# Will this change to a Trainium2 kernel pass its check?

The kernel runs 3 model parts in a row (glmedge, zamba, falcon3) on the 8 cores of one Trainium2 chip. It is written with Tile and Bass and kept as a source tree under src/, which a build step joins into one file. The check builds it, runs it in the instruction-level simulator with the race detector on, and compares the outputs with a reference. The source before the change passes.

## The change

~~~diff
--- a/src/common/partial.py
+++ b/src/common/partial.py
@@ -1,8 +1,8 @@
 from src.common import exchange, matmul
-def groups(k, n, b, banks, weights, features, sems):
+def groups(k, n, b, span, banks, weights, features, sems):
     pe, act, dve = sems
     message = k.t.m_part[:, n % 2]
-    for q in range(4):
+    for q in span:
         i = 4 * b + q
         ps, before = k.bank[banks[i % len(banks)]], i - len(banks)
         if before >= 0:
--- a/src/glmedge/down.py
+++ b/src/glmedge/down.py
@@ -1,18 +1,19 @@
 from src.common import exchange, norm, outputs, partial, stream, vectors
 from src.common.types import AF, OP
 from src.glmedge import plan
-def project(k, b):
+def project(k, b, span):
     t, s = k.t, k.s
-    if b == 0:
+    if (b, span[0]) == (0, 0):
         for i in range(3):
             k.pe.wait_ge(s.full[plan.WD[i]], plan.FULL_WD[i])
         k.pe.wait_ge(s.ffn_dve, 21)
     weights = lambda j: stream.view(k, plan.WD[j // 2], 2, 2048)[:, j % 2, :]
     features = [t.hid[:, j, b * 128:(b + 1) * 128] for j in range(6)]
-    partial.groups(k, b, b, (0, 1, 2, 3), weights, features, (s.down_pe, s.down_act, s.down_dve))
-    k.pool.wait_ge(s.down_act, 2 * b + 2)
-    k.pool.wait_ge(s.down_dve, 2 * b + 2)
-    exchange.send(k, exchange.PART, b, t.m_part[:, b % 2, :, 0:256], s.part_sent[b % 2])
+    partial.groups(k, b, b, span, (0, 1, 2, 3), weights, features, (s.down_pe, s.down_act, s.down_dve))
+    if span[-1] == 3:
+        k.pool.wait_ge(s.down_act, 2 * b + 2)
+        k.pool.wait_ge(s.down_dve, 2 * b + 2)
+        exchange.send(k, exchange.PART, b, t.m_part[:, b % 2, :, 0:256], s.part_sent[b % 2])
 def add(k, b):
     t, s, cols, ps = k.t, k.s, slice(b * 128, (b + 1) * 128), k.bank[6 + b % 2]
     k.pe.wait_ge(s.recv[exchange.PART][b], 16)
@@ -39,7 +40,8 @@
     k.pool.wait_ge(s.x2_dve, 3 * b + 3)
     exchange.send(k, exchange.X2, b, k.t.m_x2[:, b, :], s.sent)
 def store(k, b):
-    k.pe.wait_ge(k.s.bc_act, 7 + b)
+    k.pe.wait_ge(k.s.bc_act, (7, 7, 9)[b])
+    k.pe.wait_ge(k.s.out_act, b)
     k.pe.wait_ge(k.s.x2_dve, 3 * b + 1)
     outputs.turn(k, 0, b, k.t.x2, k.bank[5][:])
     outputs.send(k, 0, b)
--- a/src/schedule.py
+++ b/src/schedule.py
@@ -9,6 +9,7 @@
 from src.zamba import loads as zloads
 from src.zamba import oproj as zoproj
 from src.zamba import prep as zprep
+FRONT, REAR = (0, 1), (2, 3)
 def start(k):
     vectors.gain(k)
     for b in range(3):
@@ -16,7 +17,7 @@
     vectors.angles(k)
     stream.emit(k, loads.first(k))
     vectors.load(k)
-    stream.emit(k, loads.rest(k) + zloads.loads(k) + floads.loads(k) + zloads.last(k) + floads.last(k))
+    stream.emit(k, loads.rest(k) + zloads.early(k) + zloads.gate(k) + floads.loads(k) + floads.last(k))
     k.act.preload_act_table_set(norm.TABLE)
     consts.emit(k)
     prep.gain(k)
@@ -75,32 +76,36 @@
         ffn.project(k, j)
         ffn.activate(k, j)
     zprep.emit(k)
-    for b in range(3):
-        down.project(k, b)
-        if b > 0:
-            down.add(k, b - 1)
-            if b > 1:
-                down.hand_over(k, 0)
+    down.project(k, 0, FRONT + REAR)
+    down.project(k, 1, FRONT + REAR)
+    down.add(k, 0)
+    down.project(k, 2, FRONT)
+    down.hand_over(k, 0)
+    down.project(k, 2, REAR)
+    down.add(k, 1)
 def zamba_front(k):
     project.statistics(k, 0)
-    project.project(k, 0)
+    project.project(k, 0, 0)
+    down.hand_over(k, 1)
+    project.project(k, 0, 1)
     dt.project(k, 0)
     down.add(k, 2)
     down.tell(k)
     project.spread(k, 0)
     project.scale(k, 0)
-    down.hand_over(k, 1)
-    down.store(k, 0)
     project.statistics(k, 1)
+    project.project(k, 1, 0)
     down.hand_over(k, 2)
-    project.project(k, 1)
+    for b in range(2):
+        down.store(k, b)
+    project.project(k, 1, 1)
     dt.project(k, 1)
     project.spread(k, 1)
     project.scale(k, 1)
-    down.store(k, 1)
     zprep.factors(k)
     project.statistics(k, 2)
-    project.project(k, 2)
+    project.project(k, 2, 0)
+    project.project(k, 2, 1)
     dt.project(k, 2)
     dt.softplus(k)
     project.spread(k, 2)
@@ -112,72 +117,74 @@
     dt.turn(k)
     for i in range(4, 6):
         conv.convolve(k, i)
-    project.gate(k, 0, 0)
-    project.gate(k, 0, 1)
     link.products(k)
-def zamba_back(k):
+    for part in range(2):
+        project.gate(k, 0, part)
     for r in range(3):
         link.values(k, r)
+def zamba_back(k):
+    turn = lambda *which: [keys.turn(k, i) for i in which]
     for g in range(2):
         scan.fade(k, 0, g, 0)
-        keys.turn(k, g)
     project.gate_silu(k, 0)
     project.gate(k, 1, 0)
     scan.mix(k, 0, 0)
     scan.mix(k, 0, 1)
     gate.emit(k, 0)
-    for b in range(3):
-        outputs.arrived(k, 0, b)
     scan.fade(k, 1, 0, 0)
     scan.fade(k, 1, 0, 1)
-    keys.turn(k, 2)
+    turn(0, 1)
+    zoproj.project(k, 0, FRONT)
+    gate.sums(k, 0)
+    zoproj.project(k, 0, REAR)
+    for b in range(3):
+        outputs.arrived(k, 0, b)
+    scan.fade(k, 1, 1, 0)
+    turn(2)
+    scan.fade(k, 1, 1, 1)
+    turn(3)
     project.gate(k, 1, 1)
-    scan.fade(k, 1, 1, 0)
-    keys.turn(k, 3)
-    gate.sums(k, 0)
-    zoproj.project(k, 0)
-    scan.fade(k, 1, 1, 1)
     project.gate_silu(k, 1)
-    project.gate(k, 2, 0)
     scan.mix(k, 1, 0)
     scan.mix(k, 1, 1)
     gate.emit(k, 1)
-    keys.turn(k, 4)
-    keys.turn(k, 5)
+    project.gate(k, 2, 0)
+    turn(4, 5)
+    zoproj.add(k, 0)
     for r in range(3):
         scan.fade(k, 2, 0, r)
-        keys.turn(k, 6 + r)
+        turn(6 + r)
+    tokens.emit(k)
+    zoproj.project(k, 1, FRONT)
+    gate.sums(k, 1)
+    zoproj.project(k, 1, REAR)
+    zoproj.store(k, 0)
+    turn(9, 10)
     project.gate(k, 2, 1)
-    gate.sums(k, 1)
-    zoproj.project(k, 1)
     project.gate_silu(k, 2)
-    for b in range(9, 13):
-        keys.turn(k, b)
-    zoproj.add(k, 0)
+    turn(11, 12)
     scan.mix(k, 2, 0)
-    for b in range(13, 16):
-        keys.turn(k, b)
-    tokens.emit(k)
-    zoproj.store(k, 0)
+    turn(13, 14, 15)
+    fqkv.statistics(k)
+    fqkv.project(k)
+    fqkv.rotate(k)
     for r in range(3):
         scan.fade(k, 2, 1, r)
     scan.mix(k, 2, 1)
     gate.emit(k, 2)
-    fqkv.statistics(k)
-    fqkv.project(k)
-    fqkv.rotate(k)
-    gate.sums(k, 2)
-    zoproj.project(k, 2)
     attend.scores(k)
     attend.softmax(k)
     zoproj.add(k, 1)
+    zoproj.project(k, 2, FRONT)
+    gate.sums(k, 2)
+    attend.turn(k)
+    zoproj.project(k, 2, REAR)
+    attend.mix(k)
+    foproj.project(k)
     zoproj.store(k, 1)
-    attend.turn(k)
-    attend.mix(k)
-    zoproj.add(k, 2)
-    foproj.project(k)
     for b in range(2):
         outputs.arrived(k, 1, b)
+    zoproj.add(k, 2)
     zoproj.store(k, 2)
     final.emit(k)
 def run(tc, ins, outs):
--- a/src/zamba/loads.py
+++ b/src/zamba/loads.py
@@ -1,22 +1,23 @@
 import concourse.bass as bass
 from src.common import exchange, stream
 from src.zamba import plan
-def loads(k):
+def _halves(k, slots, of, free):
+    out = []
+    for i, slot in enumerate(slots):
+        to = stream.view(k, slot, 8, 512)
+        out.append((slot, free[i], [(to[:, a:a + 4, :], of[:, 8 * i + a:8 * i + a + 4, :]) for a in (0, 4)]))
+    return out
+def early(k):
     s = k.s
     u, pair = k.ins["zamba_w_u"].rearrange("(k p) c -> p k c", p=128), k.pid // 2
     to = stream.view(k, plan.PG, 16, 128)
     out = [(plan.PG, (s.oproj_pe, 3), [(to[:, :, 64 * i:64 * i + 64], u[:, :, bass.ds(pair * 64 + c, 64)]) for i, c in enumerate((4096, 4352))])]
-    wide = ((plan.V, u[:, :, bass.ds(k.pid * 512, 512)], ((s.qkv_pe, 3), (s.ffn_pe, 3))),
-            (plan.Z, k.ins["zamba_w_z"].rearrange("(k p) c -> p k c", p=128), ((s.recv[exchange.X2][2], 16), None)))
-    for slots, of, free in wide:
-        for i, slot in enumerate(slots):
-            to = stream.view(k, slot, 8, 512)
-            out.append((slot, free[i], [(to[:, a:a + 4, :], of[:, 8 * i + a:8 * i + a + 4, :]) for a in (0, 4)]))
-    return out
-def last(k):
-    of, out = k.ins["zamba_w_o"].rearrange("(j p) c -> p j c", p=128), []
+    out += _halves(k, plan.V, u[:, :, bass.ds(k.pid * 512, 512)], ((s.qkv_pe, 3), (s.ffn_pe, 3)))
+    of = k.ins["zamba_w_o"].rearrange("(j p) c -> p j c", p=128)
     for i, slot in enumerate(plan.O):
         to = stream.view(k, slot, 2, 2048)
-        out.append((slot, None, [(to[:, j], of[:, 2 * i + j]) for j in range(2)]))
+        out.append((slot, (s.ffn_pe, (7, 11)[i]), [(to[:, j], of[:, 2 * i + j]) for j in range(2)]))
     return out
+def gate(k):
+    return _halves(k, plan.Z, k.ins["zamba_w_z"].rearrange("(k p) c -> p k c", p=128), ((k.s.recv[exchange.X2][2], 16), None))
 
--- a/src/zamba/oproj.py
+++ b/src/zamba/oproj.py
@@ -1,15 +1,17 @@
 from src.common import exchange, norm, outputs, partial, stream
 from src.common.types import OP
 from src.zamba import plan
-def project(k, b):
+def project(k, b, span):
     t, s = k.t, k.s
-    if b == 0:
+    if (b, span[0]) == (0, 0):
         for slot in plan.O:
             k.pe.wait_ge(s.full[slot], plan.FULL)
         k.pe.wait_ge(s.lk_act, 3)
     k.pe.wait_ge(s.gt_dve, 4 * b + 4)
     weights = lambda j: stream.view(k, plan.O[j // 2], 2, 2048)[:, j % 2, :]
-    partial.groups(k, 3 + b, b, (6, 7), weights, [t.mg[:, b % 2, j, :] for j in range(4)], (s.zo_pe, s.zo_act, s.zo_dve))
+    partial.groups(k, 3 + b, b, span, (6, 7), weights, [t.mg[:, b % 2, j, :] for j in range(4)], (s.zo_pe, s.zo_act, s.zo_dve))
+    if span[-1] < 3:
+        return
     if b == 0:
         k.pool.wait_ge(s.credit[1], 16)
     k.pool.wait_ge(s.zo_act, 2 * b + 2)
--- a/src/zamba/project.py
+++ b/src/zamba/project.py
@@ -5,27 +5,29 @@
     return stream.view(k, slots[c // 8], 8, 512)[:, c % 8, cols]
 def _x(k, c, b):
     return exchange.place(k, exchange.X2, b)[:, c // 2, c % 2 * 128:c % 2 * 128 + 128]
-def project(k, b):
+def project(k, b, part):
     s = k.s
-    if b == 0:
-        for slot in (plan.PG, *plan.V):
-            k.pe.wait_ge(s.full[slot], plan.FULL)
-        k.pe.wait_ge(s.down_act, 6)
-        k.pe.wait_ge(s.down_dve, 6)
-    elif b == 2:
-        k.pe.wait_ge(s.zu_dve, 2)
-    k.pe.wait_ge(s.recv[exchange.X2][b], 16)
-    for j in range(4):
+    if part == 0:
+        if b == 0:
+            for slot in (plan.PG, *plan.V):
+                k.pe.wait_ge(s.full[slot], plan.FULL)
+            k.pe.wait_ge(s.down_act, 6)
+            k.pe.wait_ge(s.down_dve, 6)
+        elif b == 2:
+            k.pe.wait_ge(s.zu_dve, 2)
+        k.pe.wait_ge(s.recv[exchange.X2][b], 16)
+    for j in (2 * part, 2 * part + 1):
         matmul.run(k, k.bank[b % 2][:, j * 128:(j + 1) * 128], [(_weights(k, plan.V, c, slice(j * 128, j * 128 + 128)), _x(k, c, b)) for c in range(16)])
-    w = stream.view(k, plan.PG, 16, 128)
-    matmul.run(k, k.bank[2 + b % 2][:, 0:128], [(w[:, c, :], _x(k, c, b)) for c in range(16)]).then_inc(s.zp_pe, 1)
+    if part:
+        w = stream.view(k, plan.PG, 16, 128)
+        matmul.run(k, k.bank[2 + b % 2][:, 0:128], [(w[:, c, :], _x(k, c, b)) for c in range(16)]).then_inc(s.zp_pe, 1)
 def statistics(k, b):
     k.act.wait_ge(k.s.recv[exchange.X2][b], 16)
     k.act.preload_act_table_set(norm.TABLE)
     norm.gathered(k, 6 + b, exchange.sums(k, exchange.X2, b), 2048, k.t.eps5)
 def spread(k, b):
     if b > 0:
-        k.pe.wait_ge(k.s.out_act, b)
+        k.pe.wait_ge(k.s.out_act, 2)
     norm.spread(k, 6 + b, 5, 18 + 3 * b)
 def scale(k, b):
     t, s, cols = k.t, k.s, slice(4 + b * 128, 132 + b * 128)
~~~

## Review

The change reorders sends, splits projections into halves and moves weight loads earlier in the queue. In which order does the unchanged src/schedule.py issue the phases up to the zamba front?

~~~text
$ cat -n src/schedule.py | sed -n '1,80p'
1	from src.common import consts, norm, outputs, stream, vectors
2	from src.common.kernel import Kernel
3	from src.glmedge import attention, down, ffn, loads, oproj, prep, qkv
4	from src.falcon3 import attend, final, keys, tokens
5	from src.falcon3 import loads as floads
6	from src.falcon3 import oproj as foproj
7	from src.falcon3 import qkv as fqkv
8	from src.zamba import conv, dt, gate, link, project, scan
9	from src.zamba import loads as zloads
10	from src.zamba import oproj as zoproj
11	from src.zamba import prep as zprep
12	def start(k):
13	    vectors.gain(k)
14	    for b in range(3):
15	        prep.fetch(k, b)
16	    vectors.angles(k)
17	    stream.emit(k, loads.first(k))
18	    vectors.load(k)
19	    stream.emit(k, loads.rest(k) + zloads.loads(k) + floads.loads(k) + zloads.last(k) + floads.last(k))
20	    k.act.preload_act_table_set(norm.TABLE)
21	    consts.emit(k)
22	    prep.gain(k)
23	def glmedge(k):
24	    prep.warm(k, 24)
25	    for b in range(3):
26	        prep.transpose(k, b)
27	        prep.statistics(k, b)
28	    prep.double(k)
29	    prep.turn_tables(k)
30	    norm.spread(k, 0, 5, 6, 3)
31	    prep.scale_tables(k)
32	    prep.warm(k, 40)
33	    qkv.project(k, 0, 0)
34	    qkv.project(k, 0, 1)
35	    qkv.values(k, 0)
36	    qkv.project(k, 1, 0)
37	    qkv.rotate(k, 0)
38	    qkv.project(k, 1, 1)
39	    qkv.values(k, 1)
40	    attention.scores(k, 0)
41	    attention.softmax(k, 0)
42	    prep.own(k)
43	    qkv.project(k, 2, 0)
44	    qkv.rotate(k, 1)
45	    attention.transpose(k, 0)
46	    qkv.project(k, 2, 1)
47	    attention.scores(k, 1)
48	    attention.mix(k, 0)
49	    attention.softmax(k, 1)
50	    qkv.rotate(k, 2)
51	    qkv.values(k, 2)
52	    attention.scores(k, 2)
53	    attention.transpose(k, 1)
54	    attention.mix(k, 1)
55	    attention.softmax(k, 2)
56	    attention.transpose(k, 2)
57	    attention.mix(k, 2)
58	    for b in range(3):
59	        oproj.project(k, b)
60	        oproj.residual(k, b)
61	        if b > 0:
62	            oproj.hand_over(k, b - 1)
63	    oproj.hand_over(k, 2)
64	    oproj.tell(k)
65	    ffn.statistics(k, 0)
66	    ffn.project_block(k, 0)
67	    ffn.spread(k, 0)
68	    ffn.activate_block(k, 0)
69	    for b in (1, 2):
70	        ffn.statistics(k, b)
71	        ffn.project_block(k, b)
72	        ffn.spread(k, b)
73	        ffn.activate_block(k, b)
74	    for j in range(2, 6):
75	        ffn.project(k, j)
76	        ffn.activate(k, j)
77	    zprep.emit(k)
78	    for b in range(3):
79	        down.project(k, b)
80	        if b > 0:
~~~

The old order is one down.project per block after ffn.activate of pieces 2 to 5 and zprep.emit. How does the unchanged schedule go on, from line 80 to line 159?

~~~text
$ cat -n src/schedule.py | sed -n '80,159p'
80	        if b > 0:
81	            down.add(k, b - 1)
82	            if b > 1:
83	                down.hand_over(k, 0)
84	def zamba_front(k):
85	    project.statistics(k, 0)
86	    project.project(k, 0)
87	    dt.project(k, 0)
88	    down.add(k, 2)
89	    down.tell(k)
90	    project.spread(k, 0)
91	    project.scale(k, 0)
92	    down.hand_over(k, 1)
93	    down.store(k, 0)
94	    project.statistics(k, 1)
95	    down.hand_over(k, 2)
96	    project.project(k, 1)
97	    dt.project(k, 1)
98	    project.spread(k, 1)
99	    project.scale(k, 1)
100	    down.store(k, 1)
101	    zprep.factors(k)
102	    project.statistics(k, 2)
103	    project.project(k, 2)
104	    dt.project(k, 2)
105	    dt.softplus(k)
106	    project.spread(k, 2)
107	    project.scale(k, 2)
108	    down.store(k, 2)
109	    dt.run(k)
110	    for i in range(4):
111	        conv.convolve(k, i)
112	    dt.turn(k)
113	    for i in range(4, 6):
114	        conv.convolve(k, i)
115	    project.gate(k, 0, 0)
116	    project.gate(k, 0, 1)
117	    link.products(k)
118	def zamba_back(k):
119	    for r in range(3):
120	        link.values(k, r)
121	    for g in range(2):
122	        scan.fade(k, 0, g, 0)
123	        keys.turn(k, g)
124	    project.gate_silu(k, 0)
125	    project.gate(k, 1, 0)
126	    scan.mix(k, 0, 0)
127	    scan.mix(k, 0, 1)
128	    gate.emit(k, 0)
129	    for b in range(3):
130	        outputs.arrived(k, 0, b)
131	    scan.fade(k, 1, 0, 0)
132	    scan.fade(k, 1, 0, 1)
133	    keys.turn(k, 2)
134	    project.gate(k, 1, 1)
135	    scan.fade(k, 1, 1, 0)
136	    keys.turn(k, 3)
137	    gate.sums(k, 0)
138	    zoproj.project(k, 0)
139	    scan.fade(k, 1, 1, 1)
140	    project.gate_silu(k, 1)
141	    project.gate(k, 2, 0)
142	    scan.mix(k, 1, 0)
143	    scan.mix(k, 1, 1)
144	    gate.emit(k, 1)
145	    keys.turn(k, 4)
146	    keys.turn(k, 5)
147	    for r in range(3):
148	        scan.fade(k, 2, 0, r)
149	        keys.turn(k, 6 + r)
150	    project.gate(k, 2, 1)
151	    gate.sums(k, 1)
152	    zoproj.project(k, 1)
153	    project.gate_silu(k, 2)
154	    for b in range(9, 13):
155	        keys.turn(k, b)
156	    zoproj.add(k, 0)
157	    scan.mix(k, 2, 0)
158	    for b in range(13, 16):
159	        keys.turn(k, b)
~~~

Which slots and counts does the zamba plan file define for the weights?

~~~text
$ grep -rnE . src/zamba/plan.py
1:from src.common.types import BF16, F32
2:PLAN = [
3:    ("diag", "scratch", 0, [128, 5, 4, 128], BF16), ("zs", "scratch", 0, [128, 512], F32), ("sz", "scratch", 2048, [128, 2, 512], BF16),
4:    ("skipv", "scratch", 4096, [128, 512], BF16),
5:    ("u", "scratch", 5120, [128, 5, 388], BF16), ("pz", "scratch", 5120, [128, 4, 512], BF16),
6:    ("uT", "scratch", 9216, [128, 4, 384], BF16), ("pg", "scratch", 12288, [64, 2, 384], BF16), ("link", "scratch", 13824, [128, 3, 384], BF16),
7:    ("vd", "scratch", 16128, [128, 3, 512], BF16), ("ez", "scratch", 19200, [128, 2, 512], BF16),
8:    ("ga", "state", 0, [128, 512], BF16), ("gg", "state", 1024, [128, 512], BF16), ("gq", "state", 2048, [128, 4, 128], BF16),
9:    ("zy", "state", 3072, [128, 2, 128], F32), ("nrun", "state", 4096, [128, 384], BF16), ("th", "state", 4864, [128, 512], BF16),
10:    ("dx", "state", 5888, [128, 3, 8], F32), ("dl", "state", 5984, [128, 3, 8], F32), ("dt", "state", 6080, [128, 3, 8], F32),
11:    ("dh", "state", 6176, [128, 3, 8], F32), ("da", "state", 6272, [128, 3, 8], F32), ("dr", "state", 6368, [128, 3, 8], F32),
12:    ("split", "state", 6464, [128, 2, 3, 24], BF16), ("ea", "state", 6752, [128, 8], F32), ("skip", "state", 6784, [128, 4], BF16),
13:    ("go", "state", 6816, [128, 4], BF16), ("run", "state", 6848, [128, 384], BF16),
14:    ("mg", "message", 0, [128, 2, 4, 128], BF16),
15:    ("x3", "message", 12928, [128, 2, 384], BF16),
16:]
17:PG, V, Z, O = 2, (1, 3), (4, 5), (6, 7)
18:FULL = 64
~~~

Zamba O uses slots 6 and 7, with FULL 64. Which earlier weights hold slots 6 and 7?

~~~text
$ grep -rnE . src/glmedge/plan.py
1:from src.common.types import BF16, F32
2:SCALE = 0.088388348
3:PLAN = [
4:    ("x", "gather", 12384, [128, 3, 2048], BF16), ("xg", "gather", 24768, [128, 16, 384], BF16),
5:    ("xT", "state", 0, [128, 2, 384], BF16), ("xTg", "state", 1536, [128, 2, 384], F32), ("x1", "state", 4608, [128, 2, 384], F32),
6:    ("x2", "state", 7680, [128, 2, 384], BF16), ("hid", "message", 12928, [128, 6, 384], BF16),
7:    ("p", "keys", 0, [128, 6, 384], BF16), ("pT", "keys", 4608, [128, 2, 3, 384], BF16), ("junk", "keys", 9216, [128, 2048], BF16),
8:    ("cosd", "keys", 13312, [128, 3, 128], BF16), ("sind", "keys", 14080, [128, 3, 128], BF16), ("stat", "keys", 14848, [128, 4, 6], F32),
9:    ("cosT", "scratch", 0, [128, 384], F32), ("sinT", "scratch", 1536, [128, 384], F32), ("raw", "scratch", 3072, [128, 2, 3, 128], BF16),
10:    ("ra", "scratch", 5632, [128, 3, 128], F32), ("rb", "scratch", 7168, [128, 3, 128], F32), ("rot", "scratch", 8704, [128, 3, 384], BF16),
11:    ("v", "scratch", 11008, [128, 3, 128], BF16),
12:    ("gs", "scratch", 0, [128, 2, 384], F32), ("us", "scratch", 3072, [128, 2, 384], F32), ("silu", "scratch", 6144, [128, 2, 384], F32),
13:    ("sq", "scratch", 11776, [128, 2, 2, 128], BF16),
14:]
15:WKV, WQ, WO, WGU, WD = 0, 1, 2, 3, (9, 10, 0)
16:FULL_WD = (32, 32, 64)
~~~

When slots 6 and 7 fall free depends on the ffn. Which matmuls read which slots, and where is ffn_pe incremented?

~~~text
$ grep -rnE . src/glmedge/ffn.py
1:from src.common import exchange, matmul, norm, stream
2:from src.common.types import AF, OP
3:from src.glmedge import plan
4:BLOCK_BANKS = (4, 6, 7)
5:BANKS = {2: (0, 1), 3: (2, 3), 4: (4, 6), 5: (0, 1)}
6:def _x(k, c, b):
7:    return exchange.place(k, exchange.X1, b)[:, c // 2, c % 2 * 128:c % 2 * 128 + 128]
8:def statistics(k, b):
9:    k.act.wait_ge(k.s.recv[exchange.X1][b], 16)
10:    k.act.preload_act_table_set(norm.TABLE)
11:    norm.gathered(k, 3 + b, exchange.sums(k, exchange.X1, b), 2048, k.t.eps6)
12:def spread(k, b):
13:    k.pe.wait_ge(k.s.own_act, 2)
14:    norm.spread(k, 3 + b, 5, 3 * b + 9)
15:def project_block(k, b):
16:    s = k.s
17:    if b == 0:
18:        k.pe.wait_ge(s.full[plan.WGU], 32)
19:        k.pe.wait_ge(s.full[plan.WGU + 1], 32)
20:        k.pe.wait_ge(s.att_act, 6)
21:    k.pe.wait_ge(s.recv[exchange.X1][b], 16)
22:    for up in range(2):
23:        w = stream.view(k, plan.WGU + up, 16, 256)
24:        for j in range(2):
25:            pairs = [(w[:, c, j * 128:(j + 1) * 128], _x(k, c, b)) for c in range(16)]
26:            last = matmul.run(k, k.bank[BLOCK_BANKS[b]][:, (2 * up + j) * 128:(2 * up + j + 1) * 128], pairs)
27:    last.then_inc(s.ffn_pe, 1)
28:def project(k, j):
29:    s = k.s
30:    if j == 2:
31:        k.pe.wait_ge(s.att_mix, 3)
32:    elif j == 3:
33:        k.pe.wait_ge(s.ss_dve, 3)
34:    else:
35:        k.pe.wait_ge(s.ffn_dve, {4: 5, 5: 11}[j])
36:    for up in range(2):
37:        if j % 2 == 0:
38:            k.pe.wait_ge(s.full[plan.WGU + j + up], 32)
39:        w, ps = stream.view(k, plan.WGU + j // 2 * 2 + up, 16, 256)[:, :, j % 2 * 128:j % 2 * 128 + 128], k.bank[BANKS[j][up]]
40:        for b in range(3):
(64 lines in all)
~~~

How does the old back half end, and how does run join the phases?

~~~text
$ cat -n src/schedule.py | sed -n '158,215p'
158	    for b in range(13, 16):
159	        keys.turn(k, b)
160	    tokens.emit(k)
161	    zoproj.store(k, 0)
162	    for r in range(3):
163	        scan.fade(k, 2, 1, r)
164	    scan.mix(k, 2, 1)
165	    gate.emit(k, 2)
166	    fqkv.statistics(k)
167	    fqkv.project(k)
168	    fqkv.rotate(k)
169	    gate.sums(k, 2)
170	    zoproj.project(k, 2)
171	    attend.scores(k)
172	    attend.softmax(k)
173	    zoproj.add(k, 1)
174	    zoproj.store(k, 1)
175	    attend.turn(k)
176	    attend.mix(k)
177	    zoproj.add(k, 2)
178	    foproj.project(k)
179	    for b in range(2):
180	        outputs.arrived(k, 1, b)
181	    zoproj.store(k, 2)
182	    final.emit(k)
183	def run(tc, ins, outs):
184	    k = Kernel(tc, ins, outs)
185	    k.stage = outputs.staging(k)
186	    done = {}
187	    with tc.tile_critical(name="stack", done=done):
188	        start(k)
189	        glmedge(k)
190	        zamba_front(k)
191	        zamba_back(k)
192	        finish(k)
193	        done.update(outputs.done(k))
194	    outputs.store(k)
195	def finish(k):
196	    s = k.s
197	    outputs.arrived(k, 1, 2)
198	    k.pool.wait_ge(s.y_sent, 96)
199	    k.pool.wait_ge(s.told, 32)
200	    for sent in s.part_sent:
201	        k.pool.wait_ge(sent, 48)
202	    k.pool.wait_ge(s.sent, 16 * 11)
~~~

Slot 6 is WGU+3 and slot 7 is WGU+4, read in ffn.project at line 39. How does src/common/norm.py order gathered, spread, partial and attach on banks and counts?

~~~text
$ grep -rnE . src/common/norm.py
1:from src.common.types import AF, F32
2:TABLE = "natural_log_exp_and_others"
3:PLAN = [
4:    ("ss", "state", 13824, [128, 12], F32), ("rs", "state", 13888, [128, 12], F32), ("eight", "state", 13952, [128, 8], F32),
5:    ("bc", "state", 9216, [128, 6, 128], F32),
6:]
7:def gathered(k, n, parts, width, eps):
8:    k.act.wait_ge(k.s.norm_act, 3 * n - 3)
9:    k.act.activation(k.t.eight[:], parts, AF.Copy, accum_out=k.t.ss[:, n:n + 1]).then_inc(k.s.norm_act, 1)
10:    root(k, slice(n, n + 1), width, eps, 3 * n - 2)
11:def root(k, cols, width, eps, before):
12:    t, s = k.t, k.s
13:    k.act.wait_ge(s.norm_act, before)
14:    k.act.activation(t.rs[:, cols], t.ss[:, cols], AF.Ln, bias=eps[:], scale=1.0 / width).then_inc(s.norm_act, 1)
15:    k.act.wait_ge(s.norm_act, before + 1)
16:    k.act.activation(t.rs[:, cols], t.rs[:, cols], AF.Exp, scale=-0.5).then_inc(s.norm_act, 1)
17:def spread(k, n, bank, ready, count=1, first=0):
18:    t, s, ps = k.t, k.s, k.bank[bank][:, first:first + 128 * count]
19:    k.pe.wait_ge(s.norm_act, ready)
20:    k.pe.wait_ge(s.bc_act, n)
21:    for i in range(count):
22:        last = k.pe.matmul(ps[:, i * 128:(i + 1) * 128], t.rs[:, n + i:n + i + 1].to_broadcast([128, 128]), t.identf[:], start=True, stop=True)
23:    last.then_inc(s.norm_pe, count)
24:    k.act.wait_ge(s.norm_pe, n + count)
25:    k.act.copy(t.bc[:, n % 6:n % 6 + count, :], ps.rearrange("p (i t) -> p i t", i=count)).then_inc(s.bc_act, count)
26:def partial(k, squares, out, last=True):
27:    blocks = squares.shape[1]
28:    for m in range(blocks):
29:        ins = k.pe.matmul(out, squares[:, m, :], k.t.ones[:, 0:1], start=m == 0, stop=m == blocks - 1)
30:    if last:
31:        ins.then_inc(k.s.ss_pe, 1)
32:def attach(k, count, ps, message):
33:    k.dve.wait_ge(k.s.ss_pe, count)
34:    k.dve.tensor_copy(message.bitcast(F32), ps).then_inc(k.s.ss_dve, 1)
~~~

What do outputs.turn, send, arrived and store wait for, and which counts do they use?

~~~text
$ grep -rnE . src/common/outputs.py
1:from src.common.types import BF16, I32
2:PLAN = [("nat", "state", 12288, [128, 3, 256], BF16)]
3:def staging(k):
4:    return [[k.nc.dram_tensor(f"y{i}_{b}", [128, 2048], BF16, addr_space="Shared") for b in range(3)] for i in range(2)]
5:def turn(k, i, b, own, ps):
6:    half = ps.bitcast(BF16)
7:    for m in range(2):
8:        last = k.pe.transpose(half[:, m * 128:(m + 1) * 128], own[:, m, b * 128:(b + 1) * 128], k.t.ident[:])
9:    last.then_inc(k.s.out_pe, 1)
10:    k.act.wait_ge(k.s.out_pe, 3 * i + b + 1)
11:    if i == 1:
12:        k.act.wait_ge(k.s.y_sent, 48)
13:    k.act.copy(k.t.nat[:, b, :], half[:, 0:256]).then_inc(k.s.out_act, 1)
14:def send(k, i, b):
15:    k.pool.wait_ge(k.s.out_act, 3 * i + b + 1)
16:    k.pool.remote_dma_broadcast_einops(k.stage[i][b][:, :].bitcast(I32), k.t.nat[:, b, :].bitcast(I32), remote_sem=k.s.y_here[3 * i + b], local_sem=k.s.y_sent, repeat="R p c -> S p (R c)")
17:def arrived(k, i, b):
18:    k.pool.wait_ge(k.s.y_here[3 * i + b], 32)
19:    k.pool.engine_nop().then_inc(k.s.y_done[3 * i + b], 1)
20:def store(k):
21:    for i in range(2):
22:        for b in range(3):
23:            k.sp.dma_start(out=k.outs[i][b * 128:(b + 1) * 128, :], in_=k.stage[i][b][:, :])
24:    k.sp.dma_start(out=k.outs[2][:, :], in_=k.t.yo[:])
25:def done(k):
26:    s = k.s
27:    out = {(s.y_done[3 * i + b], 1): [k.stage[i][b][:, :]] for i in range(2) for b in range(3)}
28:    out[(s.yo_done, 2)] = [k.t.yo[:]]
29:    rest = [t[:] for t in k.placed if t.name != k.t.yo.name] + [b[:] for b in k.bank]
30:    for engine, sem in ((k.pe, s.end_pe), (k.act, s.end_act), (k.dve, s.end_dve), (k.pool, s.end_pool)):
31:        engine.drain().then_inc(sem, 1)
32:        out[(sem, 1)] = rest
33:    return out
~~~

Halves of zoproj now enclose gate.sums. Which banks and counts do gate.emit and gate.sums use in src/zamba/gate.py?

~~~text
$ grep -rnE . src/zamba/gate.py
1:from src.common import norm
2:from src.common.types import AF, F32, OP
3:def emit(k, b):
4:    t, s, cols = k.t, k.s, slice(b * 128, (b + 1) * 128)
5:    four = lambda a: a.rearrange("p (j t) -> p j t", j=4)
6:    wide = lambda a: a.unsqueeze(2).to_broadcast([128, 4, 128])
7:    k.dve.wait_ge(s.zc_dve, 26)
8:    k.dve.wait_ge(s.cv_pe, 6)
9:    k.dve.wait_ge(s.gt_dve, 4 * b)
10:    k.dve.tensor_tensor(out=four(t.skipv[:]), in0=t.uT[:, :, cols], in1=wide(t.skip[:]), op=OP.mult).then_inc(s.gt_dve, 1)
11:    k.dve.wait_ge(s.mx_pe, 2 * b + 2)
12:    k.dve.wait_ge(s.gt_dve, 4 * b + 1)
13:    k.dve.tensor_tensor(out=t.ga[:], in0=k.bank[4][:], in1=t.skipv[:], op=OP.add).then_inc(s.gt_dve, 1)
14:    k.dve.wait_ge(s.gt_dve, 4 * b + 2)
15:    k.dve.wait_ge(s.z_dve, 2 * b + 2)
16:    k.dve.wait_ge(s.gt_act, b)
17:    k.dve.tensor_tensor(out=t.gg[:], in0=t.ga[:], in1=t.sz[:, b % 2, :], op=OP.mult).then_inc(s.gt_dve, 1)
18:    k.dve.wait_ge(s.gt_dve, 4 * b + 3)
19:    if b == 0:
20:        k.dve.wait_ge(s.sent, 16 * 9)
21:    elif b == 2:
22:        k.dve.wait_ge(s.zo_pe, 4)
23:    k.dve.tensor_tensor(out=t.mg[:, b % 2], in0=four(t.gg[:]), in1=wide(t.go[:]), op=OP.mult).then_inc(s.gt_dve, 1)
24:    k.act.wait_ge(s.gt_dve, 4 * b + 3)
25:    k.act.wait_ge(s.ss_pe, 6 + b)
26:    k.act.activation(t.gq[:].rearrange("p j t -> p (j t)"), t.gg[:], AF.Square, scale=0.5).then_inc(s.gt_act, 1)
27:def sums(k, b):
28:    s, ps = k.s, k.bank[5][:, 384 + b:385 + b]
29:    k.pe.wait_ge(s.gt_act, b + 1)
30:    if b == 0:
31:        k.pe.wait_ge(s.bc_act, 9)
32:        k.pe.wait_ge(s.out_act, 3)
33:    norm.partial(k, k.t.gq[:], ps)
34:    k.dve.wait_ge(s.ss_pe, 7 + b)
35:    k.dve.wait_ge(s.part_sent[(3 + b) % 2], 16 * ((3 + b) // 2))
36:    k.dve.tensor_copy(k.t.m_part[:, (3 + b) % 2, :, 256:258].bitcast(F32), ps.unsqueeze(1).to_broadcast([128, 8, 1])).then_inc(s.ss_dve, 1)
~~~

The back half's output projection moves relative to keys, tokens and outputs. What do zoproj add and store wait for in src/zamba/oproj.py?

~~~text
$ grep -rnE . src/zamba/oproj.py
1:from src.common import exchange, norm, outputs, partial, stream
2:from src.common.types import OP
3:from src.zamba import plan
4:def project(k, b):
5:    t, s = k.t, k.s
6:    if b == 0:
7:        for slot in plan.O:
8:            k.pe.wait_ge(s.full[slot], plan.FULL)
9:        k.pe.wait_ge(s.lk_act, 3)
10:    k.pe.wait_ge(s.gt_dve, 4 * b + 4)
11:    weights = lambda j: stream.view(k, plan.O[j // 2], 2, 2048)[:, j % 2, :]
12:    partial.groups(k, 3 + b, b, (6, 7), weights, [t.mg[:, b % 2, j, :] for j in range(4)], (s.zo_pe, s.zo_act, s.zo_dve))
13:    if b == 0:
14:        k.pool.wait_ge(s.credit[1], 16)
15:    k.pool.wait_ge(s.zo_act, 2 * b + 2)
16:    k.pool.wait_ge(s.zo_dve, 2 * b + 2)
17:    k.pool.wait_ge(s.ss_dve, 7 + b)
18:    exchange.send(k, exchange.ZPART, b, t.m_part[:, (3 + b) % 2], s.part_sent[(3 + b) % 2])
19:def add(k, b):
20:    t, s, cols, ps = k.t, k.s, slice(b * 128, (b + 1) * 128), k.bank[5]
21:    k.act.wait_ge(s.recv[exchange.ZPART][b], 16)
22:    k.act.preload_act_table_set(norm.TABLE)
23:    norm.gathered(k, 9 + b, exchange.sums(k, exchange.ZPART, b), 4096, t.eps5)
24:    k.pe.wait_ge(s.recv[exchange.ZPART][b], 16)
25:    k.pe.wait_ge(s.ss_dve, min(8 + b, 9))
26:    k.pe.wait_ge(s.out_act, 3 + b)
27:    partial.add(k, exchange.ZPART, b, ps[:, 0:256]).then_inc(s.za_pe, 1)
28:    norm.spread(k, 9 + b, 5, 27 + 3 * b, first=256)
29:    k.dve.wait_ge(s.bc_act, 10 + b)
30:    k.dve.wait_ge(s.x3_dve, 2 * b)
31:    k.dve.tensor_tensor(out=t.zy[:], in0=ps[:, 0:256].rearrange("p (m t) -> p m t", m=2), in1=t.bc[:, 3 + b, :].unsqueeze(1).to_broadcast([128, 2, 128]), op=OP.mult).then_inc(s.x3_dve, 1)
32:    k.dve.wait_ge(s.x3_dve, 2 * b + 1)
33:    k.dve.tensor_tensor(out=t.x3[:, :, cols], in0=t.zy[:], in1=t.x2[:, :, cols], op=OP.add).then_inc(s.x3_dve, 1)
34:def store(k, b):
35:    k.pe.wait_ge(k.s.x3_dve, 2 * b + 2)
36:    outputs.turn(k, 1, b, k.t.x3, k.bank[5][:])
37:    outputs.send(k, 1, b)
~~~

The hazards are O loads into slots 6 and 7, bank 5 between spreads and stores, and the ss_dve 8 and 9 waits at src/zamba/oproj.py line 25. Gate.sums(1) now follows zoproj.add(0). Who increments or waits on ss_dve anywhere in src/?

~~~text
$ grep -rnE 'ss_dve|norm\.attach|attach\(' src
src/common/norm.py:32:def attach(k, count, ps, message):
src/common/norm.py:34:    k.dve.tensor_copy(message.bitcast(F32), ps).then_inc(k.s.ss_dve, 1)
src/common/sems.py:8:    oproj_pe oproj_dve oproj_act ss_pe ss_dve
src/zamba/gate.py:36:    k.dve.tensor_copy(k.t.m_part[:, (3 + b) % 2, :, 256:258].bitcast(F32), ps.unsqueeze(1).to_broadcast([128, 8, 1])).then_inc(s.ss_dve, 1)
src/zamba/conv.py:5:    k.pe.wait_ge(s.ss_dve, 6)
src/zamba/oproj.py:17:    k.pool.wait_ge(s.ss_dve, 7 + b)
src/zamba/oproj.py:25:    k.pe.wait_ge(s.ss_dve, min(8 + b, 9))
src/glmedge/down.py:21:        k.pe.wait_ge(s.ss_dve, 4)
src/glmedge/down.py:35:    norm.attach(k, 4 + b, ps[:, 256:257], k.t.m_x2[:, b, 256:])
src/glmedge/down.py:38:    k.pool.wait_ge(s.ss_dve, 4 + b)
src/glmedge/ffn.py:33:        k.pe.wait_ge(s.ss_dve, 3)
src/glmedge/oproj.py:14:        k.pe.wait_ge(s.ss_dve, 1)
src/glmedge/oproj.py:37:    norm.attach(k, b + 1, ps[:, 256:257], k.t.m_x1[:, b, 256:])
src/glmedge/oproj.py:38:    k.pool.wait_ge(s.ss_dve, b + 1)
~~~

Only norm.py line 34 and gate.py line 36 increment ss_dve. Slots 6 and 7 are held by the WGU pieces until their ffn_pe counts. Where do src/glmedge/ffn.py lines 40 to 64 increment ffn_pe, which the new waits 7 and 11 name?

~~~text
$ cat -n src/glmedge/ffn.py | sed -n '37,64p'
37	        if j % 2 == 0:
38	            k.pe.wait_ge(s.full[plan.WGU + j + up], 32)
39	        w, ps = stream.view(k, plan.WGU + j // 2 * 2 + up, 16, 256)[:, :, j % 2 * 128:j % 2 * 128 + 128], k.bank[BANKS[j][up]]
40	        for b in range(3):
41	            last = matmul.run(k, ps[:, b * 128:(b + 1) * 128], [(w[:, c, :], _x(k, c, b)) for c in range(16)])
42	        last.then_inc(s.ffn_pe, 1)
43	def _finish(k, step, silu, gs, us, out):
44	    k.act.wait_ge(k.s.ffn_dve, 3 * step + 1)
45	    k.act.activation(silu, gs, AF.Silu).then_inc(k.s.ffn_act, 1)
46	    k.dve.wait_ge(k.s.ffn_act, step + 1)
47	    k.dve.wait_ge(k.s.ffn_dve, 3 * step + 2)
48	    k.dve.tensor_tensor(out=out, in0=silu, in1=us, op=OP.mult).then_inc(k.s.ffn_dve, 1)
49	def activate_block(k, b):
50	    t, s, i, ps = k.t, k.s, b % 2, k.bank[BLOCK_BANKS[b]]
51	    pair = lambda a: a.rearrange("p (j t) -> p j t", j=2)
52	    bc = t.bc[:, 3 + b, :].unsqueeze(1).to_broadcast([128, 2, 128])
53	    k.dve.wait_ge(s.bc_act, 4 + b)
54	    k.dve.wait_ge(s.ffn_pe, b + 1)
55	    for up, to in ((0, t.gs), (1, t.us)):
56	        k.dve.tensor_tensor(out=pair(to[:, i, 0:256]), in0=pair(ps[:, up * 256:up * 256 + 256]), in1=bc, op=OP.mult).then_inc(s.ffn_dve, 1)
57	    _finish(k, b, pair(t.silu[:, i, 0:256]), pair(t.gs[:, i, 0:256]), pair(t.us[:, i, 0:256]), t.hid[:, 0:2, b * 128:(b + 1) * 128])
58	def activate(k, j):
59	    t, s, i, step = k.t, k.s, (j + 1) % 2, j + 1
60	    rows = t.bc[:, 3:6, :].rearrange("p b t -> p (b t)")
61	    for up, to in ((0, t.gs), (1, t.us)):
62	        k.dve.wait_ge(s.ffn_pe, 2 * j + up)
63	        k.dve.tensor_tensor(out=to[:, i], in0=k.bank[BANKS[j][up]][:, 0:384], in1=rows, op=OP.mult).then_inc(s.ffn_dve, 1)
64	    _finish(k, step, t.silu[:, i], t.gs[:, i], t.us[:, i], t.hid[:, j, :])
~~~

Those lines and the first part of the file show ffn_pe issued by ffn.py lines 27 and 42; ffn_pe is 3 + 2 * 2 = 7 after piece 3, and 11 after piece 5. Does PE meet its wait for ss_dve 8 before it issues the work that brings 8?

## Verdict

1. The change issues zoproj.add(0) before gate.sums(1), and zoproj.add(1) before gate.sums(2). In the old schedule.py gate.sums(1) (line 151) preceded add(0) (156), and gate.sums(2) (169) preceded add(1) (173).
2. src/zamba/oproj.py line 25 is unchanged: PE waits for ss_dve min(8+b, 9), so 8 for b=0.
3. A grep over src/ shows two incrementing lines: norm.py 34 (attach, three calls from glmedge/oproj.py and three from down.py) and gate.py 36 (gate.sums). After gate.sums(0), ss_dve is 3 + 3 + 1 = 7. The eighth increment is DVE's copy in gate.sums(1), which waits for ss_pe 8 (gate.py 34), made by norm.partial on PE, behind the blocked add(0). PE and DVE wait for ever.
4. O loads: slots 6 and 7 were last read by ffn.project. ffn_pe is 3+4=7 after piece 3 and 11 after piece 5, matching the new waits.
5. Bank 5 in front: bc_act 7 orders store(0) after spread(0), out_act 1 orders store(1) after store(0), out_act 2 orders spread(1).

Forecast: deadlock.

## The check

~~~text
tile_stack_glmedge_zamba_falcon3.py: 40 modules, 1512 lines
E   concourse.bass_interp.DeadlockException: Deadlock detected!
Core 5 deadlocked waiting for Sem182 (kt_pe), sem=6 is_ge 8 in I-309
Core 5 deadlocked waiting for Sem121 (bc_act), sem=9 is_ge 10 in I-3327
Core 5 deadlocked waiting for Sem181 (x3_dve), sem=0 is_ge 2 in I-3420
Core 5 deadlocked waiting for Sem139 (ss_dve), sem=7 is_ge 8 in I-3312
Core 5 deadlocked waiting for Sem120 (norm_pe), sem=9 is_ge 10 in I-3325
(cores stuck: [0, 1, 2, 3, 4, 5, 6, 7]; every core's waits and its program are in check.log)
1 failed
~~~

## Finding the cause

The run stops with ss_dve at 7 in a wait for 8, as zoproj.add(0) precedes gate.sums(1). Both use bank 5 at different columns. Where do the docs speak of PSUM accesses by bank?

~~~text
$ grep -rnE '(psum|PSUM).*(bank|race|2KB|2048|zero region|collision)|same bank' docs
(library or docs, not printed)
~~~

Which lines of lib/concourse name banks together with races, overlap or conflict in the race detector or interpreter?

~~~text
$ grep -rnE '(bank|psum|PSUM).*(race|Race|overlap|conflict|pending|collid)|(race|Race|overlap|conflict|pending).*(bank|psum|PSUM)' lib/concourse
(library or docs, not printed)
~~~

tokens.emit stands between zoproj.add(0) and gate.sums(1). Which semaphores do PE, DVE and ACT wait for in src/falcon3/tokens.py?

~~~text
$ grep -rnE . src/falcon3/tokens.py
1:from src.common import vectors
2:from src.common.types import AF, F32, I32, OP
3:def emit(k):
4:    t, s, ps = k.t, k.s, k.bank[1]
5:    tok = t.x3[:, :, 0:64].rearrange("p m (i two) -> p m i two", two=2)[:, :, :, 1]
6:    gain = t.vec[:, vectors.FA:vectors.FA + 2].unsqueeze(2).to_broadcast([128, 2, 32])
7:    halves = lambda a: a.rearrange("p m (h i) -> p h m i", h=2)
8:    k.dve.wait_ge(s.z_pe, 3)
9:    k.dve.wait_ge(s.x3_dve, 2)
10:    k.dve.tensor_tensor(out=t.sx[:], in0=tok, in1=gain, op=OP.mult).then_inc(s.fx_dve, 1)
11:    k.act.wait_ge(s.z_pe, 3)
12:    k.act.wait_ge(s.x3_dve, 2)
13:    k.act.activation(t.fsq[:], tok, AF.Square).then_inc(s.fx_act, 1)
14:    k.pe.wait_ge(s.fx_act, 1)
15:    k.pe.wait_ge(s.kt_act, 8)
16:    for m in range(2):
17:        last = k.pe.matmul(ps[:, 0:32], t.ones[:], t.fsq[:, m, :], start=m == 0, stop=m == 1)
18:    last.then_inc(s.fx_pe, 1)
19:    k.dve.wait_ge(s.fx_dve, 1)
20:    k.act.wait_ge(s.fx_pe, 1)
21:    k.pool.wait_ge(s.x3_dve, 2)
22:    for d in range(4):
23:        to = t.m_x3[:, 2 * d:2 * d + 2, :]
24:        k.dve.tensor_copy(to[:, :, 0:32].rearrange("p h (m i) -> p h m i", m=2), halves(t.sx[:])).then_inc(s.fx_dve, 1)
25:        k.act.copy(to[:, :, 32:64].bitcast(F32), ps[:, 0:32].rearrange("p (h i) -> p h i", h=2)).then_inc(s.fx_act, 1)
26:        k.pool.tensor_copy(to[:, :, 64:96].rearrange("p h (m i) -> p h m i", m=2), halves(tok)).then_inc(s.fx_pool, 1)
27:    k.pool.wait_ge(s.fx_dve, 5)
28:    k.pool.wait_ge(s.fx_act, 5)
29:    k.pool.wait_ge(s.fx_pool, 4)
30:    k.pool.remote_dma_broadcast_einops(t.xr[:].bitcast(I32), t.m_x3[:].bitcast(I32), remote_sem=s.x3_here, local_sem=s.sent, rearrange="R p S f -> S p R f")
~~~

zoproj.add(1) now precedes attend.turn, gate.sums(2) and attend.mix. Which semaphores do the engines wait for in src/falcon3/attend.py?

~~~text
$ grep -rnE . src/falcon3/attend.py
1:from src.common import consts, stream
2:from src.common.types import AF, AX, BF16, OP
3:from src.falcon3 import plan
4:def scores(k):
5:    t, s = k.t, k.s
6:    k.pe.wait_ge(s.const_pool, consts.QM)
7:    k.pe.wait_ge(s.kt_dve, 8)
8:    k.pe.wait_ge(s.fx_dve, 13)
9:    for b in range(16):
10:        for c in range(2):
11:            last = k.pe.matmul(k.bank[1][0:32, 0:257], t.qm[:, c, b * 32:b * 32 + 32], t.kT[:, b, c, 0:257], start=b + c == 0, stop=b == 15 and c == 1)
12:    last.then_inc(s.fx_pe, 1)
13:def softmax(k):
14:    t, s, ps, st = k.t, k.s, k.bank[1][0:32, 0:257], k.t.fstat
15:    step = lambda i: i.then_inc(s.fx_dve, 1)
16:    k.dve.wait_ge(s.fx_pe, 3)
17:    step(k.dve.tensor_reduce(out=st[:, 0:1], in_=ps, axis=AX.X, op=OP.max))
18:    k.dve.wait_ge(s.fx_dve, 14)
19:    step(k.dve.tensor_scalar(out=st[:, 1:2], in0=st[:, 0:1], scalar1=-plan.SCALE, scalar2=None, op0=OP.mult))
20:    k.act.wait_ge(s.fx_dve, 15)
21:    k.act.activation(t.fp[:, 0:257], ps, AF.Exp, bias=st[:, 1:2], scale=plan.SCALE, accum_out=st[:, 2:3]).then_inc(s.fx_act, 1)
22:    k.dve.wait_ge(s.fx_act, 8)
23:    step(k.dve.reciprocal(st[:, 3:4], st[:, 2:3]))
24:    k.dve.wait_ge(s.fx_dve, 16)
25:    step(k.dve.tensor_scalar(out=t.fp[:, 0:257], in0=t.fp[:, 0:257], scalar1=st[:, 3:4], scalar2=None, op0=OP.mult))
26:def turn(k):
27:    t, s = k.t, k.s
28:    half, row = k.bank[1][:].bitcast(BF16), k.bank[1][:, 64:96]
29:    k.pe.wait_ge(s.fx_dve, 17)
30:    for i in range(2):
31:        k.pe.transpose(half[:, i * 32:(i + 1) * 32], t.fp[:, i * 128:(i + 1) * 128], t.ident[0:32, 0:32])
32:    k.pe.matmul(row, t.fp[:, 256:257].to_broadcast([32, 128]), t.ident[0:32, 0:32], start=True, stop=True).then_inc(s.fx_pe, 1)
33:    k.dve.wait_ge(s.fx_pe, 4)
34:    k.dve.tensor_copy(t.fpT[:].rearrange("p i n -> p (i n)"), half[:, 0:64]).then_inc(s.fx_dve, 1)
35:    k.dve.tensor_copy(t.fpb[:], row).then_inc(s.fx_dve, 1)
36:    k.dve.wait_ge(s.fx_dve, 19)
37:    wide = [128, 2, 16, 2]
38:    k.dve.tensor_tensor(out=t.fnew[:], in0=t.fa[:, 6:8, :].unsqueeze(3).to_broadcast(wide),
39:                        in1=t.fpb[:].rearrange("p (b g) -> p b g", g=2).unsqueeze(1).to_broadcast(wide), op=OP.mult).then_inc(s.fx_dve, 1)
40:def mix(k):
(53 lines in all)
~~~

tokens.py line 15 waits for kt_act 8 and lines 8 and 11 for z_pe 3, yet tokens.emit now precedes key turns 9 to 15 and gate(2,1). Which waits does src/falcon3/qkv.py have in its new, earlier place?

~~~text
$ grep -rnE . src/falcon3/qkv.py
1:from src.common import matmul, norm, stream, vectors
2:from src.common.types import AF, AX, F32, OP
3:from src.falcon3 import plan
4:BLOCKS = (("q", 0), ("q", 256), ("k", 0), ("q", 128), ("q", 384), ("k", 128), ("v", 0), ("v", 128))
5:def statistics(k):
6:    t, s = k.t, k.s
7:    k.dve.wait_ge(s.x3_here, 16)
8:    k.dve.tensor_reduce(out=t.fss[:], in_=t.xr[:, :, 32:64].bitcast(F32).rearrange("p r i -> p i r"), axis=AX.X, op=OP.add).then_inc(s.fx_dve, 1)
9:    k.act.wait_ge(s.fx_dve, 6)
10:    k.act.preload_act_table_set(norm.TABLE)
11:    k.act.activation(t.frs[:], t.fss[:], AF.Ln, bias=t.eps6[:], scale=1.0 / 2048).then_inc(s.fx_act, 1)
12:    k.act.wait_ge(s.fx_act, 6)
13:    k.act.activation(t.frs[:], t.frs[:], AF.Exp, scale=-0.5).then_inc(s.fx_act, 1)
14:def _weights(k, name, c0, c):
15:    if name == "q":
16:        return stream.view(k, plan.Q[c // 8], 8, 512)[:, c % 8, c0:c0 + 128]
17:    return stream.view(k, plan.WK if name == "k" else plan.WV, 16, 256)[:, c, c0:c0 + 128]
18:def project(k):
19:    t, s = k.t, k.s
20:    k.pe.wait_ge(s.x3_here, 16)
21:    k.pe.wait_ge(s.fx_act, 5)
22:    for i in range(2):
23:        k.pe.wait_ge(s.full[plan.Q[i]], plan.FULL_Q[i])
24:    k.pe.wait_ge(s.full[plan.WK], plan.FULL_WK)
25:    k.pe.wait_ge(s.full[plan.WV], plan.FULL_WV)
26:    for i, (name, c0) in enumerate(BLOCKS):
27:        pairs = [(_weights(k, name, c0, c), t.xr[:, c // 2, c % 2 * 16:c % 2 * 16 + 16]) for c in range(16)]
28:        last = matmul.run(k, k.bank[1][:, 16 * i:16 * i + 16], pairs)
29:    last.then_inc(s.fx_pe, 1)
30:def rotate(k):
31:    t, s = k.t, k.s
32:    cos, sin = (t.vec[:, c:c + 1] for c in (vectors.COS, vectors.SIN))
33:    step = lambda i: i.then_inc(s.fx_dve, 1)
34:    k.dve.wait_ge(s.fx_pe, 2)
35:    k.dve.wait_ge(s.fx_act, 7)
36:    step(k.dve.tensor_tensor(out=t.fa[:], in0=k.bank[1][:, 0:128].rearrange("p (n i) -> p n i", n=8), in1=t.frs[:].unsqueeze(1).to_broadcast([128, 8, 16]), op=OP.mult))
37:    k.dve.wait_ge(s.fx_dve, 7)
38:    lo, hi = t.fa[:, 0:3, :], t.fa[:, 3:6, :]
39:    step(k.dve.tensor_scalar(out=t.ft[:, 0], in0=hi, scalar1=sin, scalar2=None, op0=OP.mult))
40:    step(k.dve.tensor_scalar(out=t.ft[:, 1], in0=lo, scalar1=sin, scalar2=None, op0=OP.mult))
(46 lines in all)
~~~

Scan mixes were reordered with the fades and gates. Which counts does mix in src/zamba/scan.py wait for?

~~~text
$ cat -n src/zamba/scan.py | sed -n '36,48p'
36	def mix(k, b, g):
37	    t, s = k.t, k.s
38	    if g == 0:
39	        k.pe.wait_ge(s.vd_dve, 3)
40	        if b > 0:
41	            k.pe.wait_ge(s.gt_dve, 4 * b - 2)
42	    k.pe.wait_ge(s.fd_dve, tile(b, g, b) + 1)
43	    for i in range(4):
44	        h = 4 * g + i
45	        out = k.bank[4][64 * (h % 2):64 * (h % 2) + 64, h // 2 * 128:h // 2 * 128 + 128]
46	        for r in range(b + 1):
47	            last = k.pe.matmul(out, t.vd[:, r, h * 64:(h + 1) * 64], t.pz[:, tile(b, g, r) % 4, i * 128:(i + 1) * 128], start=r == 0, stop=r == b)
48	    last.then_inc(s.mx_pe, 1)
~~~

The end of the back half now runs foproj before zoproj.store(1) and zoproj.add(2). Which counts do the waits in src/falcon3 name?

~~~text
$ grep -rnE wait_ge src/falcon3
src/falcon3/tokens.py:8:    k.dve.wait_ge(s.z_pe, 3)
src/falcon3/tokens.py:9:    k.dve.wait_ge(s.x3_dve, 2)
src/falcon3/tokens.py:11:    k.act.wait_ge(s.z_pe, 3)
src/falcon3/tokens.py:12:    k.act.wait_ge(s.x3_dve, 2)
src/falcon3/tokens.py:14:    k.pe.wait_ge(s.fx_act, 1)
src/falcon3/tokens.py:15:    k.pe.wait_ge(s.kt_act, 8)
src/falcon3/tokens.py:19:    k.dve.wait_ge(s.fx_dve, 1)
src/falcon3/tokens.py:20:    k.act.wait_ge(s.fx_pe, 1)
src/falcon3/tokens.py:21:    k.pool.wait_ge(s.x3_dve, 2)
src/falcon3/tokens.py:27:    k.pool.wait_ge(s.fx_dve, 5)
src/falcon3/tokens.py:28:    k.pool.wait_ge(s.fx_act, 5)
src/falcon3/tokens.py:29:    k.pool.wait_ge(s.fx_pool, 4)
src/falcon3/final.py:6:    k.dve.wait_ge(s.fin_here, 16)
src/falcon3/final.py:9:    k.dve.wait_ge(s.fx_dve, 24)
src/falcon3/final.py:12:    k.pe.wait_ge(s.fx_dve, 25)
src/falcon3/final.py:13:    k.pe.wait_ge(s.z_dve, 6)
src/falcon3/final.py:14:    k.pe.wait_ge(s.fd_act, 12)
src/falcon3/final.py:22:            k.dve.wait_ge(s.fx_pe, 7 + j)
src/falcon3/final.py:25:            k.act.wait_ge(s.fx_pe, 7 + j)
src/falcon3/attend.py:6:    k.pe.wait_ge(s.const_pool, consts.QM)
src/falcon3/attend.py:7:    k.pe.wait_ge(s.kt_dve, 8)
src/falcon3/attend.py:8:    k.pe.wait_ge(s.fx_dve, 13)
src/falcon3/attend.py:16:    k.dve.wait_ge(s.fx_pe, 3)
src/falcon3/attend.py:18:    k.dve.wait_ge(s.fx_dve, 14)
src/falcon3/attend.py:20:    k.act.wait_ge(s.fx_dve, 15)
src/falcon3/attend.py:22:    k.dve.wait_ge(s.fx_act, 8)
src/falcon3/attend.py:24:    k.dve.wait_ge(s.fx_dve, 16)
src/falcon3/attend.py:29:    k.pe.wait_ge(s.fx_dve, 17)
src/falcon3/attend.py:33:    k.dve.wait_ge(s.fx_pe, 4)
src/falcon3/attend.py:36:    k.dve.wait_ge(s.fx_dve, 19)
src/falcon3/attend.py:42:    k.pe.wait_ge(s.fx_dve, 19)
src/falcon3/attend.py:44:        k.pe.wait_ge(s.full[plan.V[i]], plan.FULL_V[i])
src/falcon3/attend.py:51:    k.dve.wait_ge(s.fx_pe, 5)
src/falcon3/attend.py:52:    k.dve.wait_ge(s.fx_dve, 20)
src/falcon3/qkv.py:7:    k.dve.wait_ge(s.x3_here, 16)
src/falcon3/qkv.py:9:    k.act.wait_ge(s.fx_dve, 6)
src/falcon3/qkv.py:12:    k.act.wait_ge(s.fx_act, 6)
src/falcon3/qkv.py:20:    k.pe.wait_ge(s.x3_here, 16)
src/falcon3/qkv.py:21:    k.pe.wait_ge(s.fx_act, 5)
src/falcon3/qkv.py:23:        k.pe.wait_ge(s.full[plan.Q[i]], plan.FULL_Q[i])
(56 lines in all)
~~~

How does src/schedule.py stand from zamba_back on?

~~~text
$ cat -n src/schedule.py | sed -n '114,190p'
114	    dt.run(k)
115	    for i in range(4):
116	        conv.convolve(k, i)
117	    dt.turn(k)
118	    for i in range(4, 6):
119	        conv.convolve(k, i)
120	    link.products(k)
121	    for part in range(2):
122	        project.gate(k, 0, part)
123	    for r in range(3):
124	        link.values(k, r)
125	def zamba_back(k):
126	    turn = lambda *which: [keys.turn(k, i) for i in which]
127	    for g in range(2):
128	        scan.fade(k, 0, g, 0)
129	    project.gate_silu(k, 0)
130	    project.gate(k, 1, 0)
131	    scan.mix(k, 0, 0)
132	    scan.mix(k, 0, 1)
133	    gate.emit(k, 0)
134	    scan.fade(k, 1, 0, 0)
135	    scan.fade(k, 1, 0, 1)
136	    turn(0, 1)
137	    zoproj.project(k, 0, FRONT)
138	    gate.sums(k, 0)
139	    zoproj.project(k, 0, REAR)
140	    for b in range(3):
141	        outputs.arrived(k, 0, b)
142	    scan.fade(k, 1, 1, 0)
143	    turn(2)
144	    scan.fade(k, 1, 1, 1)
145	    turn(3)
146	    project.gate(k, 1, 1)
147	    project.gate_silu(k, 1)
148	    scan.mix(k, 1, 0)
149	    scan.mix(k, 1, 1)
150	    gate.emit(k, 1)
151	    project.gate(k, 2, 0)
152	    turn(4, 5)
153	    zoproj.add(k, 0)
154	    for r in range(3):
155	        scan.fade(k, 2, 0, r)
156	        turn(6 + r)
157	    tokens.emit(k)
158	    zoproj.project(k, 1, FRONT)
159	    gate.sums(k, 1)
160	    zoproj.project(k, 1, REAR)
161	    zoproj.store(k, 0)
162	    turn(9, 10)
163	    project.gate(k, 2, 1)
164	    project.gate_silu(k, 2)
165	    turn(11, 12)
166	    scan.mix(k, 2, 0)
167	    turn(13, 14, 15)
168	    fqkv.statistics(k)
169	    fqkv.project(k)
170	    fqkv.rotate(k)
171	    for r in range(3):
172	        scan.fade(k, 2, 1, r)
173	    scan.mix(k, 2, 1)
174	    gate.emit(k, 2)
175	    attend.scores(k)
176	    attend.softmax(k)
177	    zoproj.add(k, 1)
178	    zoproj.project(k, 2, FRONT)
179	    gate.sums(k, 2)
180	    attend.turn(k)
181	    zoproj.project(k, 2, REAR)
182	    attend.mix(k)
183	    foproj.project(k)
184	    zoproj.store(k, 1)
185	    for b in range(2):
186	        outputs.arrived(k, 1, b)
187	    zoproj.add(k, 2)
188	    zoproj.store(k, 2)
189	    final.emit(k)
190	def run(tc, ins, outs):
~~~

fqkv needs x3_here and fx_act 5 from tokens.emit, which itself needs kt_act 8 and z_pe 3. Does restoring the three orders, with the split projections and moved loads kept, let every core finish?

The message names ss_dve, 7 where 8 is awaited: oproj.py line 25 (numbered as before the change) on PE in zoproj.add(0), which the change puts at schedule.py line 153, before gate.sums(1) at line 159 whose copy brings 8. The x3_dve, bc_act and norm_pe waits printed beside it need the same add. Two more calls with waits of this kind lie behind it. tokens.emit at line 157 waits on PE for kt_act 8 (tokens.py 15), but the turns so far bring 4 odd ones, and on DVE and ACT for z_pe 3, brought by gate(2, 1) at line 163. zoproj.add(1) at line 177 waits for ss_dve 9, brought by gate.sums(2) at line 179. The patch puts each of the three after what it waits for.

~~~diff
--- a/src/schedule.py
+++ b/src/schedule.py
@@ -150,14 +150,13 @@
     gate.emit(k, 1)
     project.gate(k, 2, 0)
     turn(4, 5)
-    zoproj.add(k, 0)
     for r in range(3):
         scan.fade(k, 2, 0, r)
         turn(6 + r)
-    tokens.emit(k)
     zoproj.project(k, 1, FRONT)
     gate.sums(k, 1)
     zoproj.project(k, 1, REAR)
+    zoproj.add(k, 0)
     zoproj.store(k, 0)
     turn(9, 10)
     project.gate(k, 2, 1)
@@ -165,6 +164,7 @@
     turn(11, 12)
     scan.mix(k, 2, 0)
     turn(13, 14, 15)
+    tokens.emit(k)
     fqkv.statistics(k)
     fqkv.project(k)
     fqkv.rotate(k)
@@ -174,9 +174,9 @@
     gate.emit(k, 2)
     attend.scores(k)
     attend.softmax(k)
-    zoproj.add(k, 1)
     zoproj.project(k, 2, FRONT)
     gate.sums(k, 2)
+    zoproj.add(k, 1)
     attend.turn(k)
     zoproj.project(k, 2, REAR)
     attend.mix(k)
~~~

The check likely passes: ss_dve reaches 8 and 9 before the adds wait for them, kt_act reaches 8 and z_pe 3 before tokens.emit, and no deadlock remains. Bank 5 keeps its order, since sums(2) follows store(0) through gt_act 3. The least certain part is a race elsewhere in the moved phases.

~~~text
tile_stack_glmedge_zamba_falcon3.py: 40 modules, 1512 lines
Relative error of output 0 in the simulator: 4.443e-03
Relative error of output 1 in the simulator: 6.683e-03
Relative error of output 2 in the simulator: 7.691e-03
1 passed
~~~

The fix was run again with one part left out at a time (lines of the changed kernel):
- src/schedule.py:153: needed; without it: E   concourse.bass_interp.DeadlockException: Deadlock detected!
- src/schedule.py:157: needed; without it: E   concourse.bass_interp.DeadlockException: Deadlock detected!
- src/schedule.py:161: needed; without it: E   concourse.bass_interp.DeadlockException: Deadlock detected!
- src/schedule.py:168: needed; without it: E   concourse._compat.FailWithoutRetryException: tile_critical(done=...) section critical_211_stack (traced at src/schedule.py:193): no instruction of the body reads or writes timed_kernel/m_x3_193: n
- src/schedule.py:177: needed; without it: E   concourse.bass_interp.DeadlockException: Deadlock detected!
- src/schedule.py:180: needed; without it: E   concourse.bass_interp.DeadlockException: Deadlock detected!

## Why

The changed src/schedule.py issues zoproj.add(0) before gate.sums(1). In add(0), src/zamba/oproj.py (line 25 before the change) makes PE wait for ss_dve 8, but DVE's copy in gate.sums(1) brings 8 and needs ss_pe 8 from PE matmuls queued behind that wait. The run stopped with ss_dve at 7. Two like misplacements lay behind it: tokens.emit (kt_act 8, z_pe 3) and zoproj.add(1) (ss_dve 9). With all three moved the kernel passed; leaving out any one removal deadlocked again, though the call then also stood at its later place, so those runs do not isolate the order alone. In the source before the change and in the version that passed, these three calls were issued after the calls that bring those counts; in the failing version, before the last of them.

Read before the verdict: src/schedule.py:1-80, src/schedule.py:80-159, src/schedule.py:158-215, src/glmedge/ffn.py:37-64.
